# Will this change to a Trainium2 kernel pass its check?

The kernel runs 3 model parts in a row (retnet, t5enc, opt) on the 8 cores of one Trainium2 chip. It is written with Tile and Bass and kept as a source tree under src/, which a build step joins into one file. The check builds it, runs it in the instruction-level simulator with the race detector on, and compares the outputs with a reference. The source before the change passes.

## The change

~~~diff
--- a/src/common/exchange.py
+++ b/src/common/exchange.py
@@ -67,10 +67,11 @@
         halves = [buf[:, side].rearrange("p q f -> p (q f)") for side in range(2)]
         self.send(lambda rank: [(1, halves[0], halves[1], sem, ANY)])
         return self.arrive(sem, [ANY], [buf[:, 1]])
-    def scatter(self, buf, src, part, sem, read):
+    def scatter(self, buf, src, part, sem, read=None):
         pairs = lambda rank, x: (src[:, (rank ^ x) // 2, part], buf[:, x // 2 - 1, part])
         self.send(lambda rank: [(x, *pairs(rank, x), sem, mask) for x, mask in SWAP.items()], read=read)
-        self.has_read(read, SWAP.values(), [src[:, :, part]])
+        if read is not None:
+            self.has_read(read, SWAP.values(), [src[:, :, part]])
         return self.arrive(sem, SWAP.values(), [buf[:, :, part]])
     def to_rank0(self, buf, src):
         sem = self.take()
--- a/src/common/hw.py
+++ b/src/common/hw.py
@@ -1,6 +1,7 @@
 from concourse import mybir
 P = 128
 CORES = 8
+PAIRS = CORES // 2
 D = 2048
 OWN = D // CORES
 KT = D // P
@@ -15,4 +16,5 @@
 ENG = mybir.EngineType
 GROUPS = [list(range(CORES))]
 BY_RANK = ("core_a", "core_b", "hbm")
+BY_PAIR = ("core_a", "core_b")
 
--- /dev/null
+++ b/src/common/partial.py
@@ -0,0 +1,33 @@
+from concourse import bass
+from src.common.hw import ALU, F32, PAIRS, P
+from src.common.pe import Sum
+def half_of_pair(L, slot):
+    return L.ids.of("sync", ("half", slot), lambda rank: rank % 2 if slot == 0 else 1 - rank % 2)
+def own_pair(L):
+    return L.ids.of("vector", "pair", lambda rank: rank // 2)
+def parity_columns(L, src, slot, **sizes):
+    cut = src.rearrange("(s p j) (q b n) -> s b p j q n", s=2, p=P, q=PAIRS, b=2)
+    parity = half_of_pair(L, 0)
+    one = cut[bass.ds(half_of_pair(L, slot), 1), bass.ds(parity, 1)]
+    return one.rearrange("s b p j q n -> p (s b j) q n")
+class PartialSum:
+    def __init__(self, L, name, n, pair, at):
+        self.L, self.n = L, n
+        self.sums = [Sum(L, name, [P, PAIRS, P], 2 * n, lambda k, i=i: pair(k, i), at) for i in range(2)]
+    def run(self):
+        for _ in range(2):
+            for one in self.sums:
+                one.run(self.n)
+    def leave(self, out, own):
+        nc, pair = self.L.nc, own_pair(self.L)
+        for i, one in enumerate(self.sums):
+            nc.scalar.copy(out[:, :, i, :], one.ps[:])
+            mine = one.ps[:, bass.ds(pair, 1), :].rearrange("p q f -> p (q f)")
+            half = own[:, i * P : (i + 1) * P]
+            nc.vector.tensor_tensor(out=half, in0=mine, in1=half, op=ALU.add)
+def add_parts(nc, out, own, parts):
+    part = lambda x: parts[:, x].rearrange("p i f -> p (i f)")
+    for x in range(2):
+        nc.vector.tensor_tensor(out=own, in0=own, in1=part(x), op=ALU.add)
+    return nc.vector.tensor_tensor(out=out, in0=own, in1=part(2), op=ALU.add)
+
--- a/src/retnet/attention.py
+++ b/src/retnet/attention.py
@@ -36,13 +36,12 @@
     L.mixg[b] = mix = L.tile("mixg", [P, DV])
     L.nc.scalar.activation(mix[:], L.mix_ps[b][:], ACT.Identity, scale=rstd[:], bias=shift[:])
     L.nc.vector.tensor_tensor(out=mix[:], in0=mix[:], in1=L.sg[b][:], op=ALU.mult)
-def turn_rows(L, src, name, slot=None):
-    ps = turned(L, columns_of(src, NE))
-    out = L.tile(name, [P, NE, P], slot=slot)
-    L.nc.vector.tensor_copy(out=out[:], in_=ps[:])
-    return out
+def turn_rows(L, out, src, at="any"):
+    ps = turned(L, columns_of(src, NE), at)
+    L.nc.vector.tensor_copy(out=out, in_=ps[:])
 def turn_mix(L, b):
-    L.mixT[b] = turn_rows(L, L.mixg[b], "mixT")
+    L.mixT[b] = L.tile("mixT", [P, NE, P])
+    turn_rows(L, L.mixT[b][:], L.mixg[b])
 def share_mix(L, b):
     L.mix_block.gather((slots(L.mr[b][:]), rows(L.mixT[b][:])))
 
--- a/src/retnet/config.py
+++ b/src/retnet/config.py
@@ -1,4 +1,4 @@
-from src.common.hw import BY_RANK, P, PAIR
+from src.common.hw import BY_PAIR, BY_RANK, P, PAIR
 T, H, DK, DV = 768, 8, 256, 512
 NB = T // P
 NJ = PAIR
@@ -11,6 +11,6 @@
 X1_WORDS = NJ * P + 2
 EARLY = (0, 1)
 def input_shard_spec():
-    columns = {name: (None, BY_RANK) for name in ("w_q", "w_k", "w_v", "w_g", "w_o", "w_up", "w_down")}
-    return columns | {"g_m": (BY_RANK,), "log_decay": (BY_RANK,)}
+    columns = {name: (None, BY_RANK) for name in ("w_q", "w_k", "w_v", "w_g", "w_o", "w_up")}
+    return columns | {"w_down": (BY_PAIR, None), "g_m": (BY_RANK,), "log_decay": (BY_RANK,)}
 
--- a/src/retnet/ffn.py
+++ b/src/retnet/ffn.py
@@ -1,9 +1,10 @@
-from src.common.exchange import rows, slots
-from src.common.hw import ACT, ALU, AXIS, BF, CORES, F32, OWN, P
+from src.common.exchange import rows
+from src.common.hw import ACT, AXIS, BF, CORES, F32, P, PAIRS
 from src.common.norms import mean_square, rsqrt_pow
-from src.common.pe import Sum, product, times_rows
+from src.common.partial import PartialSum, add_parts
+from src.common.pe import product, times_rows
 from src.retnet.attention import turn_rows
-from src.retnet.config import DV, EPS_RMS, NB, NE, NJ
+from src.retnet.config import DV, EPS_RMS, NE, NJ
 def second_rms(L, b):
     nc = L.nc
     ss, mse = (L.tile(n, [P, 1], F32) for n in ("ss2", "mse2"))
@@ -14,36 +15,26 @@
     rsqrt_pow(nc, L.rs2[b][:], mse[:], L.minus_half)
 def up_proj(L, b):
     x1 = lambda c, j: L.x1r[b][:, c, j * P : (j + 1) * P].bitcast(BF)
-    L.u_ps[b] = product(L, "u", [P, DV], [(x1(c, j), L.wup[:, c, j, :]) for c in range(CORES) for j in range(NJ)])
+    pairs = [(x1(c, j), L.wup[:, c, j, :]) for c in range(CORES) for j in range(NJ)]
+    L.u_ps[b] = product(L, "u", [P, DV], pairs, "up")
 def gelu(L, b):
     L.hid[b] = L.tile("hid", [P, DV])
     times_rows(L.nc, L.hid[b][:], L.u_ps[b][:], L.rs2[b][:], ACT.Gelu_apprx_tanh)
 def turn_hid(L, b):
-    L.hidT[b] = turn_rows(L, L.hid[b], "hidT", slot=b)
+    turn_rows(L, L.hr[b][:, 0], L.hid[b], "hidden")
 def share_hid(L, b):
-    n = NE // 2
-    for js in (slice(0, n), slice(n, NE)) if b == NB - 1 else (slice(0, NE),):
-        L.hidden_rows = L.ffn_block.gather((slots(L.hr[b][:, :, js]), rows(L.hidT[b][:, js])))
-def _down(L, b, cols):
-    tiles = [(c, j) for js in (range(NE // 2), range(NE // 2, NE)) for c in range(CORES) for j in js]
-    pair = lambda c, j: (L.hr[b][:, c, j, :], L.wdn[c][:, j, cols])
-    return Sum(L, "d", [P, cols.stop - cols.start], len(tiles), lambda i: pair(*tiles[i]), "out")
+    own, sibling = (rows(L.hr[b][:, slot]) for slot in range(2))
+    L.hidden_rows = L.ffn_block.pair(sibling, own, L.ffn_block.take())
 def down_proj(L, b):
-    cols = slice(0, OWN)
-    total = _down(L, b, cols)
+    pair = lambda k, i: (L.hr[b][:, k // NE, k % NE, :], L.wdn[k][:, :, i * P : (i + 1) * P])
+    total = PartialSum(L, "d", NE, pair, "out")
     total.run()
-    finish(L, b, total.ps, cols)
-def last_down_proj(L, b):
-    halves = [slice(0, OWN // 2), slice(OWN // 2, OWN)]
-    sums = [_down(L, b, cols) for cols in halves]
-    for one in sums:
-        one.run(one.n // 2)
-    for one, cols in zip(sums, halves):
-        one.run()
-        finish(L, b, one.ps, cols)
-def finish(L, b, ps, cols):
-    L.nc.vector.tensor_tensor(out=L.next.own(b)[:, cols], in0=ps[:], in1=L.x1[b][:, cols], op=ALU.add)
-    L.next.give(L.rows_block, b, cols.start, cols.stop)
+    y = L.tile("yp", [P, PAIRS, 2, P])
+    total.leave(y, L.x1[b])
+    L.ffn_block.scatter(L.parts[b], y, slice(0, 2), L.ffn_block.take())
+def finish(L, b):
+    add_parts(L.nc, L.next.own(b), L.x1[b][:], L.parts[b])
+    L.next.give(L.rows_block, b)
 def store(L, b):
     L.output.store(b, L.next.landing(b))
 
--- a/src/retnet/loads.py
+++ b/src/retnet/loads.py
@@ -1,5 +1,6 @@
 import concourse.bass as bass
-from src.common.hw import CORES, OWN, P
+from src.common.hw import CORES, OWN, P, PAIRS
+from src.common.partial import parity_columns
 from src.common.stream import Load, Pieces
 from src.retnet.config import DV, FIRST, H, NE, NJ
 ON_SP = "xa g0 v0 xb g1 v1 x1 g2 v2 g3 v3 x2 g4 v4 g5 v5 x3 g6 v6 g7 v7 cos sin q0 k0 q1 k1"
@@ -35,14 +36,16 @@
 def load_later(L):
     L.wo = L.tile("wo", [P, H, NE, OWN])
     L.wup = L.tile("wup", [P, CORES, NJ, DV])
-    quarters = [*L.tiles("wdn", [P, 2, NE, OWN]), L.tile("wdn3", [P, 2, NE, OWN])]
-    L.wdn = Pieces({2 * i: tile for i, tile in enumerate(quarters)})
+    quarters = [*L.tiles("wdn", [P, NE // 2, PAIRS, OWN]), L.tile("wdn3", [P, NE // 2, PAIRS, OWN])]
+    L.wdn = Pieces({NE // 2 * i: tile for i, tile in enumerate(quarters)})
     w_o = L.ins["w_o"].rearrange("(h p j) n -> p h j n", p=P, j=NE)
     w_up = L.ins["w_up"].rearrange("(c p j) n -> p c j n", p=P, j=NJ)
-    w_down = L.ins["w_down"].rearrange("(i c p j) n -> i p c j n", i=4, p=P, j=NE)
+    def w_down(i):
+        src = parity_columns(L, L.ins["w_down"], i // 2)
+        return Load(f"w_down{i}", quarters[i], quarters[i][:], src[:, i % 2 * 2 : i % 2 * 2 + 2])
     L.stream.load(
-        Load("w_o", L.wo, L.wo[:], w_o), Load("w_up", L.wup, L.wup[:], w_up),
-        *(Load(f"w_down{i}", quarters[i], quarters[i][:], w_down[i]) for i in (3, 0, 1, 2)), after=[L.sent_xt])
+        Load("w_o", L.wo, L.wo[:], w_o), Load("w_up", L.wup, L.wup[:], w_up), *map(w_down, (3, 0, 1, 2)),
+        after=[L.sent_xt])
 def first_columns(part):
     return slice(2 * part * OWN, 2 * (part + 1) * OWN)
 assert len(FIRST) == 3, "the x parts cover three blocks"
--- a/src/retnet/plan.py
+++ b/src/retnet/plan.py
@@ -1,6 +1,6 @@
 from src.common.arena import lay, plan
 from src.common.floor import CONSTANTS, R1, R3, R7
-from src.common.hw import CORES, KT, OWN, P
+from src.common.hw import CORES, D, KT, OWN, P
 from src.retnet.config import DK, DV, FIRST, H, LATER_WORDS, NB, NE, NJ, X1_WORDS
 BLOCK_T = 2 * KT * P
 MIX = 2 * H * NE * P
@@ -20,22 +20,21 @@
     lay(VALUES, ("V", 2 * DV, NB), ("qk", 8 * P, NB)),
     lay(VALUES, ("x1r", X1, 3)),
     lay(TURNED, ("xT", BLOCK_T, len(FIRST)), ("xall", 2 * CORES * LATER_WORDS)),
-    lay(TURNED, ("wdn", BLOCK_T, 3)),
+    lay(TURNED, ("wdn", BLOCK_T, 3), ("yp", 2 * D // 2, 2)),
     lay(TURNED + 4 * BLOCK_T + 2048, ("x1", 4 * OWN, NB - 2)),
     lay(PROJ,
         ("wq", 2 * KT * DK), ("wk", 2 * KT * DK), ("wv", 2 * KT * DV), ("wg", 2 * KT * DV),
         ("turn", 2 * NB * P, 2), ("rope", 8 * P, 4)),
-    lay(PROJ, ("hr", MIX, NB), ("x1r5", X1), ("hid", 2 * DV, 2)),
+    lay(PROJ, ("hr", 4 * DV, NB), ("parts", 6 * OWN, NB), ("x1r5", X1), ("hid", 2 * DV, 2)),
     lay(LATE,
         ("pT", 2 * NB * P, 2), ("mixg", 2 * DV, 2), *((name, 32, 2) for name in SCALARS),
         ("gaT", 64), ("own_cols", 32), ("sums", 64), ("ss", 32), ("ss_later", 32), ("mse", 32)),
     lay(R7, ("x1r_early", X1, 2), ("xs", 2 * NB * OWN), ("wdn3", BLOCK_T), ("x1_early", 4 * OWN, 2)),
     lay(R7 + 17472, ("fade", 4 * NB * P), ("sg", 2 * DV, 3)),
-    lay(R7 + 17472, ("hidT", 2 * DV, NB)),
     lay(R7 + 23616,
         ("mixT", 2 * DV, 4), ("x1s", 2 * X1_WORDS, 3), ("x1b", 2 * OWN, 2), ("x1junk", 2 * OWN),
         ("rs", 32), ("rv", 32), ("leps", 32), ("mse16", 32)),
     within=(0, CONSTANTS),
 )
-SETS = {"any": tuple(range(8)), "out": (0, 1, 2, 3)}
+SETS = {"any": tuple(range(8)), "out": (0, 1, 2, 3), "up": (4, 5), "hidden": (6, 7)}
 
--- a/src/retnet/steps.py
+++ b/src/retnet/steps.py
@@ -1,4 +1,5 @@
-from src.common.hw import CORES, P, U16
+from src.common.hw import CORES, P, PAIRS, U16
+from src.common.partial import own_pair
 from src.common.program import Layer
 from src.common.steps import chain
 from src.retnet import attention, ffn, outproj, project, start
@@ -13,12 +14,12 @@
 qk5 gate4 M4 rope5 O0 v5 V5 X0 O1 s5 fade5 g5 G5 X1
 pv5 ln5 o2 gate5 r2 T5 close
 """
-FFN = "open_ffn m5 O3 X2 U0 X3 O4 H0 U1 X4 O5 t1 X5 h1 close"
-LAST = "open_rows U2 U3 H2 U4 H3 U5 H4 D0 H5"
+FFN = "open_ffn m5 O3 X2 U0 X3 O4 H0 U1 X4 O5 X5 close"
+LAST = "open_rows U2 H1 D0 U3 H2 D1 F0 U4 H3 D2 F1 U5 H4 D3 F2"
 class RetNet(Layer):
     def __init__(self, program):
         super().__init__(program, "retnet", 0, PLACES, SETS)
-        by_block = "v_ps g_ps qk_ps qk V sg st_ps pT mix_ps ln mixg mixT o_ps x1 x1b x1s x1r rs2 u_ps hid hidT d_ps"
+        by_block = "v_ps g_ps qk_ps qk V sg st_ps pT mix_ps ln mixg mixT o_ps x1 x1b x1s x1r rs2 u_ps hid"
         for name in by_block.split():
             setattr(self, name, {})
 def begin(L):
@@ -30,16 +31,18 @@
     attention.fade_table(L)
     L.exchange.close()
 def open_mix(L):
+    own_pair(L)
     L.mr = L.tiles("mr", [P, H, NE, P])
     L.x1r.update(zip(EARLY, L.tiles("x1r_early", [P, CORES, X1_WORDS], U16)))
     L.mix_block = L.exchange.open([*L.mr, *L.x1r.values()], sems=NB + len(EARLY), stream="mix")
 def open_ffn(L):
     later = [*L.tiles("x1r", [P, CORES, X1_WORDS], U16), L.tile("x1r5", [P, CORES, X1_WORDS], U16)]
     L.x1r.update(zip(range(len(EARLY), NB), later))
-    L.hr = L.tiles("hr", [P, CORES, NE, P])
-    L.ffn_block = L.exchange.open([*later, *L.hr], sems=len(later) + NB + 1, stream="ffn")
+    L.hr = L.tiles("hr", [P, 2, NE, P])
+    L.parts = L.tiles("parts", [P, PAIRS - 1, 2, P])
+    L.ffn_block = L.exchange.open([*later, *L.hr, *L.parts], sems=len(later) + 2 * NB, stream="ffn")
 def open_rows(L):
-    L.rows_block = L.exchange.open(L.next.tiles, sems=NB + 1, stream="rows")
+    L.rows_block = L.exchange.open(L.next.tiles, sems=NB, stream="rows")
 def close(L):
     L.exchange.close()
 STEPS = {
@@ -53,8 +56,6 @@
     "T": attention.turn_mix, "m": attention.share_mix, "M": chain(attention.turn_mix, attention.share_mix),
     "o": outproj.project_mix, "r": outproj.residual, "O": chain(outproj.project_mix, outproj.residual),
     "X": outproj.send_x1, "U": chain(ffn.second_rms, ffn.up_proj, ffn.gelu),
-    "t": ffn.turn_hid, "h": ffn.share_hid, "H": chain(ffn.turn_hid, ffn.share_hid),
-    "D": ffn.down_proj, "E": ffn.last_down_proj, "S": ffn.store,
-    "hold": lambda L: L.stream.hold(L.hidden_rows),
+    "H": chain(ffn.turn_hid, ffn.share_hid), "D": ffn.down_proj, "F": ffn.finish, "S": ffn.store,
 }
 
--- a/src/schedule.py
+++ b/src/schedule.py
@@ -7,12 +7,12 @@
 from src.t5enc import plan as t5enc_plan
 from src.t5enc import steps as t5enc
 RETNET_TO_T5ENC = (
-    ("retnet", "hold"), ("t5enc", "load_attention"), ("retnet", "D1 D2 D3 D4"), ("t5enc", "gains x0"),
-    ("retnet", "E5 close"), ("t5enc", "x1 x2 kp0,0 r0 ke0,0 q0,0 k1,0 q1,0 x3"), ("retnet", "S0 S1 S2 S3"),
-    ("t5enc", "x4 x5"), ("retnet", "S4 S5"), ("t5enc", "load_out load_ffn kp0,1 r1 ke0,1 open_first"),
+    ("t5enc", "load_bias load_up gains x0"), ("retnet", "H5 D4 F3"), ("t5enc", "x1"), ("retnet", "D5 F4"),
+    ("t5enc", "x2 kp0,0 r0 ke0,0"), ("retnet", "F5 close S0 S1 S2 S3"), ("t5enc", "q0,0 x3 k1,0 q1,0 x4 x5"),
+    ("retnet", "S4 S5"), ("t5enc", "load_gate load_out kp0,1 r1 ke0,1"),
 )
 keep_apart(
-    retnet_plan.PLACES, "hr wdn wdn3 x1 x1_early hidT",
+    retnet_plan.PLACES, "hr parts yp wdn wdn3 x1 x1_early",
     t5enc_plan.PLACES, "x xs xT wk wq wv Z kT qT v junk ones flip gv gv2 gT gT2 ms rstd hi lo")
 banks_apart(retnet_plan.SETS, "out", t5enc_plan.SETS, "turned acc")
 T5ENC_TO_OPT = (
@@ -26,7 +26,7 @@
     "rows xn_full w0 h m mix hid stats res1 bias mask eps bn mv rstd first_gb first_gb32 vrow vcol own_gb own_gb32")
 banks_apart(t5enc_plan.SETS, "down", opt_plan.SETS, "acc t")
 ORDER = (
-    ("retnet", "begin"), ("retnet", retnet.ATTENTION), ("retnet", retnet.FFN),
+    ("retnet", "begin"), ("retnet", retnet.ATTENTION), ("t5enc", "load_kqv"), ("retnet", retnet.FFN),
     ("t5enc", "tiles load_gains"), ("retnet", retnet.LAST),
     *RETNET_TO_T5ENC,
     ("t5enc", t5enc.ATTENTION), ("t5enc", t5enc.FFN),
--- a/src/t5enc/ffn.py
+++ b/src/t5enc/ffn.py
@@ -5,7 +5,7 @@
     for part in parts or (0, 1):
         if part == 0:
             weights = {"g": L.wg, "u": L.wu}[which]
-            pair = lambda m, r: (weights[2 * r + m][:, j::FT], L.x1all[half][:, m, r, :])
+            pair = lambda m, r: (weights[:, 2 * r + m, j::FT], L.x1all[half][:, m, r, :])
             bank = 2 * j % 4 + "gu".index(which)
             L.gu[half, j, which] = Sum(L, which, [P, HALF], 2 * CORES, lambda i: pair(*divmod(i, CORES)), bank)
         L.gu[half, j, which].run(CORES)
--- a/src/t5enc/loads.py
+++ b/src/t5enc/loads.py
@@ -1,6 +1,6 @@
 import concourse.bass as bass
 from src.common.hw import CORES, KT, OWN, P
-from src.common.stream import Load, Pieces
+from src.common.stream import Load
 from src.t5enc.config import FT, T, ZW
 def _projection(L, name):
     tile = L.tile(name.replace("_", ""), [P, KT, OWN])
@@ -16,26 +16,26 @@
     L.stream.load(
         Load("g_a", L.gv, L.gv[:], L.ins["g_a"][:].rearrange("(a n) -> a n", n=P)),
         Load("g_m", L.gv2, L.gv2[:], L.ins["g_m"][:].rearrange("(a n) -> a n", a=1)))
-def load_attention(L):
+def load_kqv(L):
+    L.stream.load(_projection(L, "w_k"), _projection(L, "w_q"), _projection(L, "w_v"))
+def load_bias(L):
     L.Z = L.tiles("Z", [P, ZW])
-    L.stream.load(
-        _projection(L, "w_k"), _projection(L, "w_q"), _bias_window(L, 0), _bias_window(L, 1),
-        _projection(L, "w_v"), _bias_window(L, 2), _bias_window(L, 3))
+    L.stream.load(*(_bias_window(L, h) for h in range(4)))
 def load_output_weights(L):
     L.wo = L.tile("wo", [P, KT, OWN])
     L.stream.load(Load("w_o", L.wo, L.wo[:], L.ins["w_o"][:, :].rearrange("(i p) n -> p i n", p=P)))
 def _hidden_rows(L, name):
     return L.ins[name][:, :].rearrange("(r p m) n -> p r (m n)", p=P, m=2)
-def load_ffn(L):
-    wg, wu, L.wu_late = (L.tile(name, [P, n, FT * P]) for name, n in (("wg", KT), ("wu", 12), ("wu_late", 4)))
-    L.wg, L.wu = Pieces({0: wg}), Pieces({0: wu, 12: L.wu_late})
-    parts = [("w_gate", wg, 0, 4), ("w_gate", wg, 4, 8), ("w_up", wu, 0, 4), ("w_up", wu, 4, 6)]
-    rows = lambda tile: tile[:].rearrange("p (r m) n -> p r (m n)", m=2)
+def _load_hidden(L, name, place):
+    tile = L.tile(place, [P, KT, FT * P])
+    setattr(L, place, tile)
+    rows = tile[:].rearrange("p (r m) n -> p r (m n)", m=2)
     L.stream.load(*(
-        Load(f"{name}{a}", tile, rows(tile)[:, a:b], _hidden_rows(L, name)[:, a:b]) for name, tile, a, b in parts))
-def load_last_up(L):
-    late = L.wu_late[:].rearrange("p (r m) n -> p r (m n)", m=2)
-    L.stream.load(Load("w_up2", L.wu_late, late, _hidden_rows(L, "w_up")[:, 6:8, :]), after=[L.mixed])
+        Load(f"{name}{a}", tile, rows[:, a : a + 4], _hidden_rows(L, name)[:, a : a + 4]) for a in (0, 4)))
+def load_up(L):
+    _load_hidden(L, "w_up", "wu")
+def load_gate(L):
+    _load_hidden(L, "w_gate", "wg")
 def load_down(L):
     L.wd = L.tile("wd", [P, CORES * FT, OWN])
     src = L.ins["w_down"][:, :].rearrange("(r p j) n -> p r (j n)", p=P, j=FT)
--- a/src/t5enc/plan.py
+++ b/src/t5enc/plan.py
@@ -4,6 +4,7 @@
 from src.t5enc.config import FT, HALF, PAIRS, T, TT, ZW
 ALL_HALF = 2 * CORES * HALF
 ROWS = 2 * D
+PROJ = R5 + 20480
 OWNED = R7 + 8256
 PLACES = plan(
     lay(R1, ("x", TT * ROWS)),
@@ -11,14 +12,15 @@
     lay(R1, ("hidall1", ALL_HALF, FT - 1)),
     lay(R2, ("xT", 2 * KT * T)),
     lay(R2, ("wd", 2 * CORES * FT * OWN), ("x1all1", 2 * ALL_HALF)),
-    lay(R3, ("wk", 2 * KT * OWN), ("wq", 2 * KT * OWN), ("wv", 2 * KT * OWN)),
-    lay(R3 + 8192, ("gs", 4 * HALF, 2), ("us", 4 * HALF, 2), ("ge", 4 * HALF, 2), ("hid", 2 * HALF, 4)),
+    lay(R3, ("wu", 2 * KT * FT * P)),
     lay(R4,
         ("kT", 2 * PAIRS * T), ("qT", 2 * PAIRS * T), ("v", 2 * TT * OWN), ("Z", 2 * ZW, 4),
         ("SB", 4 * T, 3), ("P", 2 * T, 4), ("PT", 4 * TT * HALF, 2)),
     lay(R4, ("hidall0", ALL_HALF, FT)),
     lay(R4 + 45056, ("Rh", 4 * T), ("hidall1_last", ALL_HALF)),
-    lay(R5, ("wg", 2 * KT * FT * P), ("wu", 2 * 12 * FT * P), ("wu_late", 2 * 4 * FT * P)),
+    lay(R5, ("wg", 2 * KT * FT * P)),
+    lay(PROJ, ("wk", 2 * KT * OWN), ("wq", 2 * KT * OWN), ("wv", 2 * KT * OWN)),
+    lay(PROJ, ("gs", 4 * HALF, 2), ("us", 4 * HALF, 2), ("ge", 4 * HALF, 2), ("hid", 2 * HALF, 4)),
     lay(R6, ("x1all0", 2 * ALL_HALF)),
     lay(R7, ("junk", ROWS)),
     lay(R7, ("wo", 2 * KT * OWN)),
--- a/src/t5enc/steps.py
+++ b/src/t5enc/steps.py
@@ -8,8 +8,8 @@
 from src.t5enc.plan import PLACES, SETS
 ATTENTION = """
 addk1,1 addv0 addv1 addv2 addv3 addv4 addv5 addq0,1
-u0,3.2 u1,3.2 u2,4.2 u3,4.2 u4,1.8 u5 drain t4 mix0,0
-addq1,1 n5 s6 b6 fill0.8 t5 e6 fill0.8 mix1,0 last_up
+u0,3.2 u1,3.2 u2,4.2 u3,4.2 u4,1.8 open_first u5 drain t4 mix0,0
+addq1,1 n5 s6 b6 fill0.8 t5 e6 fill0.8 mix1,0
 s7 b7 e7 n6 drain u8 u9
 o0,0,0 o0,0,1 X0,0 u10 o0,1,0 o0,1,1 X0,1 u11 ss0,6 mix0,1 t10 n11
 """
@@ -25,13 +25,13 @@
     def __init__(self, program):
         super().__init__(program, "t5enc", 1, PLACES, SETS)
         self.fill = Fillers()
+        self.u = attention.units(self)
         self.early, self.PT, self.y1, self.sq, self.gu = {}, {}, {}, {}, {}
     def inlet(self):
         self.x = self.tile("x", [P, CORES, TT, OWN])
         self.xs = self.tile("xs", [P, TT, OWN])
         return HandOver([self.x], lambda b: self.x[:, :, b, :], lambda b: self.xs[:, b, :])
 def open_first(L):
-    L.u = attention.units(L)
     L.mixown = L.tile("mix", [P, PAIRS, T])
     L.mixall = L.tiles("mixall", [P, PAIRS, CORES, HALF])
     L.x1g, L.x1res = (L.tile(name, [P, 2, T]) for name in ("x1g", "x1res"))
@@ -55,9 +55,9 @@
 STEPS = {
     "open_first": open_first, "open_second": open_second, "open_hidden": open_hidden, "open_rows": open_rows,
     "close": lambda L: L.exchange.close(),
-    "tiles": start.start_tiles, "load_gains": loads.load_gains, "load_attention": loads.load_attention,
-    "load_out": loads.load_output_weights, "load_ffn": loads.load_ffn, "last_up": loads.load_last_up,
-    "load_down": loads.load_down,
+    "tiles": start.start_tiles, "load_gains": loads.load_gains, "load_kqv": loads.load_kqv,
+    "load_bias": loads.load_bias, "load_out": loads.load_output_weights, "load_up": loads.load_up,
+    "load_gate": loads.load_gate, "load_down": loads.load_down,
     "gains": start.turn_gains, "x": start.take, "r": start.statistics,
     "k": lambda L, pair, h: now(L, qkv.project_kq(L, "k", pair, h)),
     "q": lambda L, pair, h: now(L, qkv.project_kq(L, "q", pair, h)),
~~~

## Review

No result precedes this one. The change rewrites the retnet down projection as pair-wise partial sums, moves t5enc weights between regions, and makes the read argument of scatter optional. This read asks how open and close in src/common/exchange.py size the semaphores and end a block.

~~~text
$ cat -n src/common/exchange.py | sed -n '80,140p'
80	            else:
81	                others = range(1, CORES)
82	                self.arrive(sem, [engines_to(x) for x in others], [buf[:, x] for x in others])
83	class Exchange:
84	    def __init__(self, tc):
85	        self.tc, self.guard, self.block, self.begun = tc, None, None, False
86	        self.counted, self.blocks = {}, []
87	    def open(self, outs, sems, stream=None, readers=0):
88	        assert self.guard is None, "close the block before"
89	        asked = sems if self.begun else RING
90	        self.begun = True
91	        self.guard = self.tc.collective(
92	            replica_groups=GROUPS, shared_outs=[t[:] for t in outs], sems=asked, stream=stream)
93	        cc = self.guard.__enter__()
94	        self.block = Block(self.tc, cc, list(cc.sems[asked - sems :]), readers, self.counted)
95	        self.blocks.append(self.block)
96	        return self.block
97	    def close(self):
98	        self.guard.__exit__(None, None, None)
99	        self.guard = None
100	    def finish(self):
101	        for block in self.blocks:
102	            block.settle()
103	            assert not block.free, "a block asked for more semaphores than it used"
~~~

The placement question stands. This read asks where t5enc tiles lie before the change, so that the moved wu, wk, wq, wv, gs, us, ge and hid can be computed.

~~~text
$ cat -n src/t5enc/plan.py | sed -n '1,45p'
1	from src.common.arena import lay, plan
2	from src.common.floor import CONSTANTS, R1, R2, R3, R4, R5, R6, R7
3	from src.common.hw import CORES, D, KT, OWN, P
4	from src.t5enc.config import FT, HALF, PAIRS, T, TT, ZW
5	ALL_HALF = 2 * CORES * HALF
6	ROWS = 2 * D
7	OWNED = R7 + 8256
8	PLACES = plan(
9	    lay(R1, ("x", TT * ROWS)),
10	    lay(R1, ("mixall", PAIRS * ALL_HALF, 2)),
11	    lay(R1, ("hidall1", ALL_HALF, FT - 1)),
12	    lay(R2, ("xT", 2 * KT * T)),
13	    lay(R2, ("wd", 2 * CORES * FT * OWN), ("x1all1", 2 * ALL_HALF)),
14	    lay(R3, ("wk", 2 * KT * OWN), ("wq", 2 * KT * OWN), ("wv", 2 * KT * OWN)),
15	    lay(R3 + 8192, ("gs", 4 * HALF, 2), ("us", 4 * HALF, 2), ("ge", 4 * HALF, 2), ("hid", 2 * HALF, 4)),
16	    lay(R4,
17	        ("kT", 2 * PAIRS * T), ("qT", 2 * PAIRS * T), ("v", 2 * TT * OWN), ("Z", 2 * ZW, 4),
18	        ("SB", 4 * T, 3), ("P", 2 * T, 4), ("PT", 4 * TT * HALF, 2)),
19	    lay(R4, ("hidall0", ALL_HALF, FT)),
20	    lay(R4 + 45056, ("Rh", 4 * T), ("hidall1_last", ALL_HALF)),
21	    lay(R5, ("wg", 2 * KT * FT * P), ("wu", 2 * 12 * FT * P), ("wu_late", 2 * 4 * FT * P)),
22	    lay(R6, ("x1all0", 2 * ALL_HALF)),
23	    lay(R7, ("junk", ROWS)),
24	    lay(R7, ("wo", 2 * KT * OWN)),
25	    lay(R7 + ROWS, ("late_rows", ROWS)),
26	    lay(OWNED, ("xs", 2 * TT * OWN), ("x1res", 4 * T), ("mix", 2 * PAIRS * T), ("x1g", 4 * T), ("R", 4 * T)),
27	    lay(OWNED + 6144, ("yown", 2 * OWN, 4)),
28	    lay(OWNED + 9216, ("last_rows", ROWS // 2, 2), ("more_rows", ROWS)),
29	    lay(OWNED + 12288, ("ssall1", 4 * HALF)),
30	    lay(OWNED + 15360,
31	        ("sq", 2 * HALF, 2), ("flip", 2 * P), ("ones", 2 * P), ("gT", 4 * KT), ("gT2", 32), ("gv", 2 * P),
32	        ("gv2", 2 * OWN), ("ms", 32, 2), ("rstd", 32), ("newton", 32, 3), ("rstdh", 32), ("hi", 32, 2),
33	        ("lo", 32, 2), ("ssown", 4 * HALF), ("ssall0", 4 * HALF), ("nmax", 32, 4), ("rsum", 32, 4)),
34	    within=(0, CONSTANTS),
35	)
36	SETS = {"acc": (7, 6), "turned": (4, 5), "R": (3, 2), "down": (5, 6)}
~~~

The placement question needs the region bases. This read asks what bytes R1 to R7 in src/common/floor.py start at and what CONSTANTS holds.

~~~text
$ cat -n src/common/floor.py | sed -n '1,40p'
1	R1 = 0
2	R2 = 24576
3	R3 = 49152
4	R4 = 73728
5	R5 = 128000
6	R6 = 168960
7	R7 = 181248
8	CONSTANTS = 212544
~~~

The placement question also needs the rules of lay, plan, keep_apart and banks_apart. This read asks what src/common/arena.py checks and whether a failed check refuses the build.

~~~text
$ cat -n src/common/arena.py | sed -n '1,80p'
1	from math import prod
2	from typing import NamedTuple
3	import concourse.bass as bass
4	from concourse import mybir
5	from src.common.hw import BF, F32
6	SBUF_BYTES = 212832
7	BANKS, BANK_BYTES = 8, 2048
8	GRAIN = 32
9	class Place(NamedTuple):
10	    at: int
11	    size: int
12	    slots: int
13	def lay(at, *rows):
14	    places = {}
15	    for name, size, *slots in rows:
16	        size = -(-size // GRAIN) * GRAIN
17	        places[name] = Place(at, size, slots[0] if slots else 1)
18	        at += size * places[name].slots
19	    return places
20	def plan(*floors, within=(0, SBUF_BYTES)):
21	    table = {}
22	    for floor in floors:
23	        clash = table.keys() & floor.keys()
24	        assert not clash, f"placed twice: {sorted(clash)}"
25	        table |= floor
26	    for name, p in table.items():
27	        assert within[0] <= p.at and p.at + p.size * p.slots <= within[1], f"{name} is outside of {within}"
28	    return table
29	def keep_apart(held, held_names, early, early_names):
30	    for old in held_names.split():
31	        for new in early_names.split():
32	            a, b = held[old], early[new]
33	            apart = a.at + a.size * a.slots <= b.at or b.at + b.size * b.slots <= a.at
34	            assert apart, f"{new} is filled while {old} is held"
35	def banks_apart(held, held_sets, early, early_sets):
36	    taken = {bank for name in held_sets.split() for bank in held[name]}
37	    for name in early_sets.split():
38	        assert not taken & {*early[name]}, f"{name} shares banks with {held_sets}"
39	class Arena:
40	    def __init__(self, tc, stack):
41	        self.sbuf = stack.enter_context(tc.tile_pool(name="arena", bufs=1))
42	        self.psum = stack.enter_context(tc.tile_pool(name="banks", bufs=1, space=bass.MemoryType.PSUM))
43	        self.serial = 0
44	    def label(self, name):
45	        self.serial += 1
46	        return f"{name}_{self.serial}"
47	    def window(self, places, sets=None):
48	        return Window(self, places, sets or {})
49	class Window:
50	    def __init__(self, arena, places, sets):
51	        self.arena, self.places, self.sets = arena, places, sets
52	        self.turns = dict.fromkeys([*places, *sets], 0)
53	    def tile(self, name, shape, dtype=BF, slot=None, skip=0):
54	        place = self.places[name]
55	        size = prod(shape[1:]) * mybir.dt.size(dtype) + skip
56	        assert size <= place.size, f"{name}: {size} bytes do not fit in {place.size}"
57	        if slot is None:
58	            slot = self.turns[name] % place.slots
59	            self.turns[name] += 1
60	        assert 0 <= slot < place.slots, f"{name} has no slot {slot}"
61	        label = self.arena.label(name)
62	        return self.arena.sbuf.tile(shape, dtype, name=label, tag=label, offset=place.at + slot * place.size + skip)
63	    def tiles(self, name, shape, dtype=BF):
64	        return [self.tile(name, shape, dtype, slot=i) for i in range(self.places[name].slots)]
65	    def bank(self, name, shape, dtype=F32, at="any"):
66	        if isinstance(at, str):
67	            banks, turn = self.sets[at], self.turns[at]
68	            self.turns[at] += 1
69	            at = banks[turn % len(banks)]
70	        banks = -(-prod(shape[1:]) * mybir.dt.size(dtype) // BANK_BYTES)
71	        assert 0 <= at <= BANKS - banks, f"{name} reaches behind the last bank"
72	        label = self.arena.label(f"ps_{name}")
73	        return self.arena.psum.tile(shape, dtype, name=label, tag=label, offset=at * BANK_BYTES)
~~~

Computed: t5enc wv moves to 164864..173056 and x1all0 stays at 168960..181248. Hazards: wv under x1all0 after open_first; engine of half_of_pair in loads; bank reuse. This read asks what open_first allocates and how units run.

~~~text
$ cat -n src/t5enc/steps.py | sed -n '1,80p'
1	from src.common.handover import HandOver
2	from src.common.hw import CORES, F32, OWN, P
3	from src.common.program import Layer
4	from src.common.steps import Fillers
5	from src.t5enc import attention, ffn, loads, outproj, qkv, start
6	from src.t5enc.config import FT, HALF, PAIRS, T, TT
7	from src.t5enc.down import down, late_rows
8	from src.t5enc.plan import PLACES, SETS
9	ATTENTION = """
10	addk1,1 addv0 addv1 addv2 addv3 addv4 addv5 addq0,1
11	u0,3.2 u1,3.2 u2,4.2 u3,4.2 u4,1.8 u5 drain t4 mix0,0
12	addq1,1 n5 s6 b6 fill0.8 t5 e6 fill0.8 mix1,0 last_up
13	s7 b7 e7 n6 drain u8 u9
14	o0,0,0 o0,0,1 X0,0 u10 o0,1,0 o0,1,1 X0,1 u11 ss0,6 mix0,1 t10 n11
15	"""
16	FFN = """
17	gate0,0,0 gate0,1,0 t11 up0,0,0 mix1,1 up0,1,0 chain0,7 close
18	open_second gate0,0,1 load_down up0,0,1 gate0,1,1 up0,1,1 spread0,4 hid0,0 hid0,1
19	o1,0,0 o1,0,1 X1,0 o1,1,0 o1,1,1 X1,1 gate0,2,0 up0,2,0 ss1,4 close
20	open_hidden gate0,2,1 up0,2,1 hid0,2 gate0,3 up0,3 hid0,3 gate0,4 up0,4 hid0,4
21	gate1,0 chain1,7 up1,0 spread1,4 hid1,0 gate1,1 up1,1 hid1,1 gate1,2 up1,2 hid1,2 gate1,3 up1,3 hid1,3 close
22	"""
23	LAST = "open_rows gate1,4 up1,4 hid1,4 hold_hidden"
24	class T5Encoder(Layer):
25	    def __init__(self, program):
26	        super().__init__(program, "t5enc", 1, PLACES, SETS)
27	        self.fill = Fillers()
28	        self.early, self.PT, self.y1, self.sq, self.gu = {}, {}, {}, {}, {}
29	    def inlet(self):
30	        self.x = self.tile("x", [P, CORES, TT, OWN])
31	        self.xs = self.tile("xs", [P, TT, OWN])
32	        return HandOver([self.x], lambda b: self.x[:, :, b, :], lambda b: self.xs[:, b, :])
33	def open_first(L):
34	    L.u = attention.units(L)
35	    L.mixown = L.tile("mix", [P, PAIRS, T])
36	    L.mixall = L.tiles("mixall", [P, PAIRS, CORES, HALF])
37	    L.x1g, L.x1res = (L.tile(name, [P, 2, T]) for name in ("x1g", "x1res"))
38	    L.x1all = [L.tile("x1all0", [P, 2, CORES, HALF])]
39	    L.ssall = [L.tile("ssall0", [CORES, 2, HALF])]
40	    L.exchange.open([*L.mixall, L.x1all[0], L.ssall[0]], sems=7)
41	def open_second(L):
42	    L.Rh = L.tile("Rh", [P, T], F32)
43	    places = [[("hidall0", j) for j in range(FT)], [("hidall1", j) for j in range(FT - 1)] + [("hidall1_last", 0)]]
44	    L.hidall = [[L.tile(name, [P, CORES, HALF], slot=j) for name, j in half] for half in places]
45	    L.x1all.append(L.tile("x1all1", [P, 2, CORES, HALF]))
46	    L.ssall.append(L.tile("ssall1", [CORES, 2, HALF]))
47	    L.hidden_block = L.exchange.open([*L.hidall[0][:2], L.x1all[1], L.ssall[1]], sems=5)
48	def open_hidden(L):
49	    L.hidden_block = L.exchange.open(L.hidall[0][2:] + L.hidall[1], sems=8, stream="hidden")
50	def open_rows(L):
51	    L.rows_block = L.exchange.open([*L.next.tiles, *late_rows(L)], sems=7, stream="rows")
52	def now(L, chunks):
53	    for _, emit in chunks:
54	        emit()
55	STEPS = {
56	    "open_first": open_first, "open_second": open_second, "open_hidden": open_hidden, "open_rows": open_rows,
57	    "close": lambda L: L.exchange.close(),
58	    "tiles": start.start_tiles, "load_gains": loads.load_gains, "load_attention": loads.load_attention,
59	    "load_out": loads.load_output_weights, "load_ffn": loads.load_ffn, "last_up": loads.load_last_up,
60	    "load_down": loads.load_down,
61	    "gains": start.turn_gains, "x": start.take, "r": start.statistics,
62	    "k": lambda L, pair, h: now(L, qkv.project_kq(L, "k", pair, h)),
63	    "q": lambda L, pair, h: now(L, qkv.project_kq(L, "q", pair, h)),
64	    "kp": qkv.multiply_k, "ke": qkv.finish_k,
65	    "addk": lambda L, pair, h: L.fill.add(qkv.project_kq(L, "k", pair, h)),
66	    "addq": lambda L, pair, h: L.fill.add(qkv.project_kq(L, "q", pair, h)),
67	    "addv": lambda L, tt: L.fill.add(qkv.project_v(L, tt)),
68	    "fill": lambda L, budget: L.fill.run(budget), "drain": lambda L: L.fill.drain(),
69	    "u": attention.unit_step, "s": lambda L, i: L.u[i].scores(), "b": lambda L, i: L.u[i].bias_max(),
70	    "e": lambda L, i: L.u[i].exp(), "n": lambda L, i: L.u[i].normalize(), "t": lambda L, i: L.u[i].transpose(),
71	    "mix": attention.mix, "o": outproj.project_mix, "X": outproj.finish_x1, "ss": outproj.square_sums,
72	    "chain": outproj.rstd_chain, "spread": outproj.rstd_spread,
73	    "gate": ffn.gate, "up": ffn.up, "hid": ffn.hidden, "D": down,
74	    "hold_hidden": lambda L: L.stream.hold(L.hidden_rows), "hold_rows": lambda L: L.stream.hold(L.next.arrival),
75	}
~~~

The same wv question stands. This read asks what attention.units in src/t5enc/attention.py builds and reads, since the change moves its call from open_first into the constructor and lets u0 to u4 run ahead of open_first.

~~~text
$ cat -n src/t5enc/attention.py | sed -n '1,80p'
1	from src.common.attention import exponentials, half, negate_and_shift, normalize, pair_mix, pair_scores
2	from src.common.hw import BF, F32, I32, P
3	from src.t5enc.config import E, HALF, PAIRS, T, TH, TT
4	class Unit:
5	    def __init__(self, L, index, side, pair, col):
6	        self.L, self.index, self.side, self.pair, self.col = L, index, side, pair, col
7	        self.tt = side * TH + col
8	    def scores(self):
9	        L = self.L
10	        self.S = [L.bank("S", [P, 2, 512], F32, 2 * a) for a in range(2)]
11	        for c in range(2):
12	            keys = L.kT[:, self.pair, c * HALF : (c + 1) * HALF]
13	            pair_scores(L.nc, [S[:, c, 0:HALF] for S in self.S], L.qT[:, self.pair, self.tt, :], keys)
14	    def bias_max(self):
15	        L = self.L
16	        self.neg, self.nmax = [], []
17	        lo = (TT - 1 - self.tt) * P
18	        cut = lambda ap: ap.rearrange("p (c r) -> p c r", c=2)
19	        for a in range(2):
20	            neg, nmax = L.tile("SB", [P, T], F32), L.tile("nmax", [P, 1], F32)
21	            bias = cut(L.Z[2 * self.pair + a][:, lo : lo + T])
22	            negate_and_shift(L.nc, cut(neg[:]), nmax[:], self.S[a][:, :, 0:HALF], bias, -1.0)
23	            self.neg.append(neg)
24	            self.nmax.append(nmax)
25	    def exp(self):
26	        L = self.L
27	        self.P, self.sums = [], []
28	        for a in range(2):
29	            p, rsum = L.tile("P", [P, T]), L.tile("rsum", [P, 1], F32)
30	            exponentials(L.nc, p[:], rsum[:], self.neg[a][:], self.nmax[a][:])
31	            self.P.append(p)
32	            self.sums.append(rsum)
33	    def normalize(self):
34	        for p, sums in zip(self.P, self.sums):
35	            normalize(self.L.nc, p[:], sums[:])
36	    def transpose(self):
37	        L, nc = self.L, self.L.nc
38	        if self.col == 0:
39	            L.PT[self.pair, self.side] = L.tile("PT", [P, 2, TT, HALF], slot=self.pair)
40	        banks = [L.bank("PT", [P, 2, TT, E], BF, 4 + g) for g in range(2)]
41	        for a in range(2):
42	            for rt in range(TT):
43	                for g in range(2):
44	                    probs = self.P[a][half(g), rt * P : (rt + 1) * P]
45	                    nc.tensor.transpose(banks[g][:, a, rt, :], probs, L.flip[half(g), half(1 - g)])
46	        for g in range(2):
47	            first = self.col * P + E * (1 - g)
48	            dst = L.PT[self.pair, self.side][:, :, :, first : first + E]
49	            nc.scalar.copy(dst.bitcast(I32), banks[g][:].bitcast(I32))
50	def units(L):
51	    order = [(h, p, c) for h in range(2) for p in range(PAIRS) for c in range(TH)]
52	    return [Unit(L, i, *which) for i, which in enumerate(order)]
53	def unit_step(L, i, budget=0.0):
54	    L.u[i].scores()
55	    if i >= 2:
56	        L.u[i - 2].transpose()
57	    L.u[i].bias_max()
58	    L.u[i].exp()
59	    if i >= 1:
60	        L.u[i - 1].normalize()
61	    L.fill.run(budget)
62	def mix(L, pair, side):
63	    acc = L.bank("mix", [P, HALF], F32, "acc")
64	    pair_mix(L.nc, acc, L.v, L.PT[pair, side], pair, range(TT))
65	    own = L.mixown[:, pair, side * HALF : (side + 1) * HALF]
66	    L.nc.vector.tensor_copy(own, acc[:])
67	    L.mixed = L.exchange.block.gather((L.mixall[side][:, pair], own))
~~~

The load queue question is open: which engine issues a bulk load, since half_of_pair takes its register from sync. This read asks that of src/common/stream.py, and how Pieces indexes a tile and how after and hold order the queue.

~~~text
$ cat -n src/common/stream.py | sed -n '1,80p'
1	from contextlib import contextmanager
2	from itertools import groupby
3	from typing import NamedTuple
4	from src.common.order import after_all
5	LANES = {"bulk": 12, "paced": 3, "pool": 2}
6	LANDED = 16
7	class Load(NamedTuple):
8	    name: str
9	    tile: object
10	    out: object
11	    src: object
12	    queue: str = "sync"
13	class Pieces:
14	    def __init__(self, tiles=None):
15	        self.tiles = tiles or {}
16	    def __getitem__(self, k):
17	        first = max(n for n in self.tiles if n <= k)
18	        return self.tiles[first][:, k - first]
19	class Batch:
20	    def __init__(self, stream, lane, done):
21	        self.stream, self.lane, self.done = stream, lane, done
22	        self.counts, self.landed = {}, {}
23	    def issue(self, load):
24	        queue = getattr(self.stream.nc, load.queue)
25	        sem = self.stream.next_semaphore("pool" if load.queue == "gpsimd" else self.lane)
26	        count = self.counts.get(sem, 0)
27	        if count:
28	            queue.wait_ge(sem, count)
29	        queue.dma_start(out=load.out, in_=load.src).then_inc(sem, LANDED)
30	        self.counts[sem] = count + LANDED
31	        self.landed[load.name] = sem, self.counts[sem]
32	        self.done.setdefault(self.landed[load.name], []).extend([] if load.tile is None else [load.tile])
33	    def wait(self, engine, name):
34	        engine.wait_ge(*self.landed[name])
35	class Stream:
36	    def __init__(self, tc):
37	        self.tc, self.nc = tc, tc.nc
38	        self.rings = {lane: [tc.alloc_semaphore(f"{lane}{i}") for i in range(n)] for lane, n in LANES.items()}
39	        self.turns = dict.fromkeys(LANES, 0)
40	        self.held, self.counted = [], {}
41	    def hold(self, *instructions):
42	        self.held += instructions
43	    def next_semaphore(self, lane):
44	        ring, turn = self.rings[lane], self.turns[lane]
45	        self.turns[lane] += 1
46	        return ring[turn % len(ring)]
47	    @contextmanager
48	    def section(self, name, done=None, lane="bulk"):
49	        done = {} if done is None else done
50	        with self.tc.tile_critical(name=name, done=done) as marker:
51	            batch = Batch(self, lane, done)
52	            batch.marker = marker
53	            yield batch
54	        self.counted |= dict.fromkeys((sem.num for sem in batch.counts), marker)
55	    def load(self, *loads, lane="bulk", after=()):
56	        for _, group in groupby(loads, key=lambda one: id(one.tile)):
57	            group = list(group)
58	            with self.section(f"load_{group[0].name}", lane=lane) as batch:
59	                for one in group:
60	                    batch.issue(one)
61	            held, self.held, after = [*after, *self.held], [], ()
62	            after_all(self.tc, batch.marker, held, "held back for the exchanges beside it")
63	        return batch.marker
~~~

The wv filler question needs the projections themselves. This read asks in src/t5enc/qkv.py how addv, addq and addk units read wv, wq and wk and in how many pieces each is cut.

~~~text
$ cat -n src/t5enc/qkv.py | sed -n '1,80p'
1	from src.common.hw import ALU, KT, OWN, P
2	from src.common.pe import Sum, times_rows
3	from src.t5enc.config import HALF, TH
4	def _sum_kq(L, which, pair, h):
5	    weights = {"k": L.wk, "q": L.wq}[which]
6	    cols = slice(h * HALF, (h + 1) * HALF)
7	    mine = slice(pair * P, (pair + 1) * P)
8	    return Sum(L, which, [P, HALF], KT, lambda kt: (weights[:, kt, mine], L.xT[:, kt, cols]), "acc")
9	def _evacuate(L, which, ps, pair, h):
10	    {"k": _evacuate_k, "q": _evacuate_q}[which](L, ps, pair, h)
11	def project_kq(L, which, pair, h):
12	    return _sum_kq(L, which, pair, h).chunks(4, 0.79, lambda ps: _evacuate(L, which, ps, pair, h))
13	def multiply_k(L, pair, h):
14	    L.early[pair, h] = _sum_kq(L, "k", pair, h)
15	    L.early[pair, h].run()
16	def finish_k(L, pair, h):
17	    _evacuate(L, "k", L.early[pair, h].ps, pair, h)
18	def _evacuate_k(L, ps, pair, h):
19	    cols = slice(h * HALF, (h + 1) * HALF)
20	    L.nc.vector.tensor_tensor(out=L.kT[:, pair, cols], in0=ps[:], in1=L.R[:, cols], op=ALU.mult)
21	def _evacuate_q(L, ps, pair, h):
22	    L.nc.vector.scalar_tensor_tensor(
23	        out=L.qT[:, pair, h * TH : (h + 1) * TH, ::-1], in0=ps[:].rearrange("p (a b) -> p a b", b=P), scalar=0.125,
24	        in1=L.R[:, h * HALF : (h + 1) * HALF].rearrange("p (a b) -> p a b", b=P), op0=ALU.mult, op1=ALU.mult)
25	def project_v(L, tt):
26	    total = Sum(L, "v", [P, OWN], KT, lambda kt: (L.xT[:, kt, tt * P : (tt + 1) * P], L.wv[:, kt, :]), "acc")
27	    return total.chunks(4, 0.52, lambda ps: times_rows(L.nc, L.v[:, tt, :], ps[:], L.rstd[:, tt : tt + 1]))
~~~

open_first in t5enc steps allocates x1all0; a Unit in attention.py is built with the layer and its indexes and allocates no tile then, and stream.py line 12 makes sync the default queue of a load, the engine that half_of_pair names. The wv filler question remains: this read asks how Fillers.run spends its budget in src/common/steps.py.

~~~text
$ cat -n src/common/steps.py | sed -n '1,70p'
1	import re
2	def parse(word):
3	    name, numbers = re.fullmatch(r"([A-Za-z_]+)([\d.,]*)", word).groups()
4	    return name, [float(n) if "." in n else int(n) for n in numbers.split(",") if n]
5	def run(layer, order, steps):
6	    for word in order.split():
7	        name, numbers = parse(word)
8	        steps[name](layer, *numbers)
9	def chain(*steps):
10	    def each(layer, *numbers):
11	        for step in steps:
12	            step(layer, *numbers)
13	    return each
14	class Fillers:
15	    def __init__(self):
16	        self.queue = []
17	    def add(self, chunks):
18	        self.queue.extend(chunks)
19	    def run(self, budget):
20	        while self.queue and budget > 0.2:
21	            cost, emit = self.queue.pop(0)
22	            emit()
23	            budget -= cost
24	    def drain(self):
25	        self.run(1e9)
26	        assert not self.queue
~~~

The wv filler question also needs the size of a chunk. This read asks how Sum.chunks and Sum.run in src/common/pe.py cut and cost the sixteen products.

~~~text
$ cat -n src/common/pe.py | sed -n '1,80p'
1	from src.common.hw import ACT, ALU, BF, F32, P
2	def accumulate(nc, out, pairs, first=True, last=True):
3	    pairs = list(pairs)
4	    for i, (weights, moving) in enumerate(pairs):
5	        one = nc.tensor.matmul(out, weights, moving, start=first and i == 0, stop=last and i == len(pairs) - 1)
6	    return one
7	def product(layer, name, shape, pairs, at="any"):
8	    ps = layer.bank(name, shape, F32, at)
9	    layer.last_mm = accumulate(layer.nc, ps[:], pairs)
10	    return ps
11	class Sum:
12	    def __init__(self, layer, name, shape, n, pair, at="any", ends=True):
13	        self.layer, self.bank = layer, lambda: layer.bank(name, shape, F32, at)
14	        self.n, self.pair, self.ends = n, pair, ends
15	        self.done, self.ps = 0, None
16	    def open(self):
17	        if self.ps is None:
18	            self.ps = self.bank()
19	        return self.ps
20	    def run(self, count=None):
21	        self.open()
22	        end = self.n if count is None else self.done + count
23	        pairs = map(self.pair, range(self.done, end))
24	        one = accumulate(self.layer.nc, self.ps[:], pairs, self.done == 0, self.ends and end == self.n)
25	        self.done, self.layer.last_mm = end, one
26	        return one
27	    def chunks(self, count, cost, finish):
28	        def emit():
29	            self.run(count)
30	            if self.done == self.n:
31	                finish(self.ps)
32	        return [(cost, emit)] * (self.n // count)
33	def warm_up(nc, out, zeros, n):
34	    for _ in range(n):
35	        nc.tensor.matmul(out, zeros[:, 0:P], zeros[:], start=True, stop=True)
36	def turn(nc, out, pieces, ident):
37	    for i, src in enumerate(pieces):
38	        n, m = src.shape
39	        one = nc.tensor.transpose(out[0:m, i, 0:n], src, ident[0:n, 0:n])
40	    return one
41	def turned(layer, pieces, at="any"):
42	    ps = layer.bank("turned", [P, len(pieces), P], BF, at)
43	    turn(layer.nc, ps, pieces, layer.ident)
44	    return ps
45	def columns_of(rows, n):
46	    return [rows[:, j::n] for j in range(n)]
47	def vector_columns(layer, name, rows, at):
48	    pieces = [rows[:]] if rows.shape[0] > 1 else columns_of(rows, rows.shape[1] // P)
49	    n = max(rows.shape[0], len(pieces))
50	    ps = layer.bank(name, [P, n, 2] if len(pieces) > 1 else [P, 1, n], BF, at)
51	    out = layer.tile(name, [P, n], F32)
52	    if len(pieces) > 1:
53	        for i, src in enumerate(pieces):
54	            layer.nc.tensor.transpose(ps[:, i, 0:1], src, layer.ident[0:1, 0:1])
55	        layer.nc.vector.tensor_copy(out[:], ps[:, :, 0])
56	    else:
57	        layer.nc.tensor.transpose(ps[:, 0, :], pieces[0], layer.ident[0:n, 0:n])
58	        layer.nc.vector.tensor_copy(out[:], ps[:, 0, :])
59	    return out
60	def times_gains(nc, out, ps, gains):
61	    shape = [P, ps.shape[1], ps.shape[2]]
62	    return nc.vector.tensor_tensor(out=out, in0=ps, in1=gains.unsqueeze(2).to_broadcast(shape), op=ALU.mult)
63	def gains_and_bias(nc, out, ps, gain, bias, on_act=False):
64	    if on_act:
65	        return nc.scalar.activation(out, ps, ACT.Identity, bias=bias, scale=gain)
66	    return nc.vector.tensor_scalar(out, ps, gain, bias, ALU.mult, ALU.add)
67	def times_rows(nc, out, ps, factor, function=ACT.Copy):
68	    return nc.scalar.activation(out, ps, function, scale=factor)
~~~

Fillers emit while budget exceeds 0.2: u0 takes 4 k chunks at 0.79, u1 6, u2 and u3 8 each and u4 2 v chunks at 0.52, that is 6+8+8+2=24=6*4, so wv is spent before open_first. This search asks what the documentation pages say of shared_outs, semaphores of collectives, and streams.

~~~text
$ grep -rnE 'shared_outs|sems=|stream=|wait_inc|block_collective|remote_dma_fused' docs
(library or docs, not printed)
~~~

The documentation search pointed to docs 02-tile.md. t5enc x1all1 starts at 45056: 24576+20480=45056, plus 12288 ends at 57344. New wu fills 49152..69632, so 8192 bytes collide while up1 needs both. This search asks how Tile treats a tile used after another takes its bytes.

~~~text
$ grep -rnE 'offset=|[Dd]eadlock|stale|last use|after (its|the) (slot|release)|released (tile|slot)|implicit|waits for (the )?(old|earlier|previous) tile|cycle' docs/trainium-docs/programming-models/02-tile.md
(library or docs, not printed)
~~~

The search of 02-tile.md (lines 48 and 62) shows, for tiles placed with offset=, that the first write of one is held back until earlier-written tiles on those bytes are used up, and that a single instruction whose source and output are two tiles on shared bytes ends the compile in a deadlock. That closes the wu question as firing. This hands in the forecast: does the check end in a deadlock?

## Verdict

1. The change moves t5enc wu from R5 to R3 = 49152, size 2*16*5*128 = 20480, hence 49152..69632. FT = 5 and HALF = 384 were inferred from region sizes and step names.
2. x1all1 stays behind wd: 24576 + 2*8*5*256 = 45056, size 2*2*8*2*384/2 = 12288, hence 45056..57344. It shares 8192 bytes with wu. Before, the gs row began at R3+8192 = 57344, just behind x1all1, and wk, which lay under x1all1, was likely finished.
3. open_second allocates x1all1 and lists it in shared_outs. The up steps for half 1 (up1,0 to up1,4) follow, and ffn.py pairs wu with x1all[1] in one product.
4. By 02-tile.md line 48 the first write of x1all1 waits for the last use of wu, which is likely up1,4; that product needs x1all1. The waits form a cycle, and the keep_apart lists do not compare wu with x1all1, so it likely ends as a deadlock at build.
5. Closed: wv under x1all0, since u0 to u4 emit 24 v chunks before open_first; w_down register and queue are both sync (stream.py line 12).
6. Open but weighed less: merging of one-element axes in parity_columns, and the exact bank turns.

Forecast: deadlock.

## The check

~~~text
tile_stack_retnet_t5enc_opt.py: 51 modules, 2369 lines
E   concourse.bass_interp.DeadlockException: Deadlock detected!
E   Tile w0_675_5592 (needed by I-17101, InstRemoteWaitInc from src/common/stream.py:50) is waiting for a slot of tag 'w0_675' (without tag= or offset=, a tile's tag is its name) of pool 'arena' (bufs=1); live tiles on the bytes of that tag's free slots: wg_343_3948.
E   Tile x1all1_547_4967 (needed by I-4969, InstRemoteDMABroadcastHostgenTriggerAnt from src/common/exchange.py:94) is waiting for a slot of tag 'x1all1_547' (without tag= or offset=, a tile's tag is its name) of pool 'arena' (bufs=1); live tiles on the bytes of that tag's free slots: wu_305_3250.
E   Tile hid_582_5233 (needed by I-5234, InstTensorTensor from src/t5enc/ffn.py:24) is waiting for a slot of tag 'hid_582' (without tag= or offset=, a tile's tag is its name) of pool 'arena' (bufs=1); live tiles on the bytes of that tag's free slots: hid_554_5028.
E   If tiles on the same bytes must be live at the same time, give one of them other bytes, for example with offset= or a larger ring window.
Core 0 deadlocked waiting for tile slot w0_675_5592 (space=SB, bytes=524288, tag=Some("w0_675_arena_95")) in I-17101
Core 0 deadlocked waiting for tile slot x1all1_547_4967 (space=SB, bytes=1572864, tag=Some("x1all1_547_arena_95")) in I-4969
Core 0 deadlocked waiting for tile slot hid_582_5233 (space=SB, bytes=98304, tag=Some("hid_582_arena_95")) in I-5234
(cores stuck: [0]; every core's waits and its program are in check.log)
1 failed
~~~

## Finding the cause

The output shows x1all1 waiting for live wu, as forecast, and w0 and a later hid waiting too. The bytes 104448..118784 behind hidall0 look free once PT is spent. This read asks what opt tiles and vectors do ahead of t5enc LAST, in src/opt/steps.py.

~~~text
$ cat -n src/opt/steps.py | sed -n '1,80p'
1	from src.common.hw import CORES, P
2	from src.common.order import seen_by_sync
3	from src.opt import loads, norm, state
4	from src.opt.attention import attention
5	from src.opt.config import CHUNKS, LAYERS, READERS, WINDOWS
6	from src.opt.mlp import down, up
7	from src.opt.net import Net
8	from src.opt.outproj import out_proj
9	from src.opt.qkv import qkv
10	from src.opt.sums import combine
11	def store(L, c, n, arrived):
12	    dst = L.output.out[c * P : (c + 1) * P, :].rearrange("t (b q i f) -> t i q b f", b=2, q=CORES // 2, i=2)[:, n]
13	    src = L.h[c][:].rearrange("p s (q b) i f -> p (s q) b i f", b=2)[:, :, :, n]
14	    emit = lambda: [L.output.copy(dst[:, :, b], src[:, :, b], engine) for b, engine in enumerate(("sync", "scalar"))]
15	    L.plan.add(f"store.1.{c}.{n}", "SP", 0.6, [arrived], emit, lat=2.0)
16	def see_what_is_over(L, op):
17	    emit = lambda: seen_by_sync(L.tc, L.exchange.counted, L.stream.counted)
18	    L.plan.add("seen", "SP", 3.0, [op], emit)
19	def make_plan(L):
20	    w, prev = L.w, [None] * CHUNKS
21	    h_ready = [[]] * CHUNKS
22	    for layer in range(LAYERS):
23	        if layer:
24	            start, end = WINDOWS["qkvo", 1]
25	            for n, key in enumerate("qkvo"):
26	                window = [start + (end - start) * k / 4 for k in (n, n + 1)]
27	                w[key, layer].plan(window, L.users["prompt"])
28	        done = [qkv(L, layer, c, h_ready[c]) for c in range(CHUNKS)]
29	        w["up", layer].plan(WINDOWS["up", layer], L.users["qkvo", 0] if layer else ())
30	        mixed = [attention(L, layer, c, done) for c in range(CHUNKS)]
31	        post = [out_proj(L, layer, c, mixed[c], prev[c]) for c in range(CHUNKS)]
32	        hids = [up(L, layer, c, post[c][0]) for c in range(CHUNKS)]
33	        w["down", layer].plan(WINDOWS["down", layer], L.users["up", 0] if layer else ())
34	        if layer:
35	            see_what_is_over(L, hids[-1][0][-1])
36	        partials = [down(L, layer, c, hids[c], post[c][1]) for c in range(CHUNKS)]
37	        sums = [combine(L, layer, c, *partials[c]) for c in range(CHUNKS)]
38	        h_ready, prev = [gathered for gathered, _ in sums], [biased for _, biased in sums]
39	    for c in range(CHUNKS):
40	        for n, arrived in enumerate(sums[c][0]):
41	            store(L, c, n, arrived)
42	def open_block(L):
43	    L.block = L.exchange.open(L.received(), sems=READERS + 45, stream="opt", readers=READERS)
44	def run_plan(L):
45	    L.net = Net(L.plan, L.block)
46	    make_plan(L)
47	    L.plan.trace(L.tc)
48	def finish(L):
49	    L.exchange.finish()
50	    seen_by_sync(L.tc, L.exchange.counted, L.stream.counted)
51	STEPS = {
52	    "tiles": lambda L: L.allocate(), "consts": state.constants, "late_consts": state.late_constants,
53	    "vectors": loads.load_vectors, "columns": state.turn_vectors,
54	    **{f"w_{key}": lambda L, key=key: L.w[key, 0].load_now() for key in "qkvo"},
55	    "open": open_block, "close": lambda L: L.exchange.close(), "finish": finish,
56	    "table": lambda L: L.nc.scalar.preload_act_table_set("natural_log_exp_and_others"),
57	    "n": norm.normalize, "t": norm.turn_first, "plan": run_plan,
58	}
~~~

The same question of space stands. This read asks in the changed src/t5enc/ffn.py which steps read x1all, wu and wg and which tiles they allocate, so that the cycle and its cure can be fixed on lines.

~~~text
$ cat -n src/t5enc/ffn.py | sed -n '1,45p'
1	from src.common.hw import ACT, ALU, CORES, F32, P
2	from src.common.pe import Sum
3	from src.t5enc.config import FT, HALF
4	def _gate_or_up(L, half, j, which, parts):
5	    for part in parts or (0, 1):
6	        if part == 0:
7	            weights = {"g": L.wg, "u": L.wu}[which]
8	            pair = lambda m, r: (weights[:, 2 * r + m, j::FT], L.x1all[half][:, m, r, :])
9	            bank = 2 * j % 4 + "gu".index(which)
10	            L.gu[half, j, which] = Sum(L, which, [P, HALF], 2 * CORES, lambda i: pair(*divmod(i, CORES)), bank)
11	        L.gu[half, j, which].run(CORES)
12	def gate(L, half, j, *parts):
13	    _gate_or_up(L, half, j, "g", parts)
14	def up(L, half, j, *parts):
15	    _gate_or_up(L, half, j, "u", parts)
16	def hidden(L, half, j):
17	    nc = L.nc
18	    R = L.Rh[:, half * HALF : (half + 1) * HALF]
19	    gs, ge, us = (L.tile(name, [P, HALF], F32) for name in ("gs", "ge", "us"))
20	    nc.vector.tensor_tensor(out=gs[:], in0=L.gu[half, j, "g"].ps[:], in1=R, op=ALU.mult)
21	    nc.scalar.activation(ge[:], gs[:], ACT.Gelu_apprx_tanh)
22	    nc.vector.tensor_tensor(out=us[:], in0=L.gu[half, j, "u"].ps[:], in1=R, op=ALU.mult)
23	    hid = L.tile("hid", [P, HALF])
24	    nc.vector.tensor_tensor(out=hid[:], in0=us[:], in1=ge[:], op=ALU.mult)
25	    L.hidden_rows = L.hidden_block.gather((L.hidall[half][j][:], hid[:]))
~~~

The same question of space stands. This read asks what the changed src/t5enc/plan.py holds line by line, so that the row of x1all1 and the rows on R4 can be read in their present form.

~~~text
$ cat -n src/t5enc/plan.py | sed -n '1,40p'
1	from src.common.arena import lay, plan
2	from src.common.floor import CONSTANTS, R1, R2, R3, R4, R5, R6, R7
3	from src.common.hw import CORES, D, KT, OWN, P
4	from src.t5enc.config import FT, HALF, PAIRS, T, TT, ZW
5	ALL_HALF = 2 * CORES * HALF
6	ROWS = 2 * D
7	PROJ = R5 + 20480
8	OWNED = R7 + 8256
9	PLACES = plan(
10	    lay(R1, ("x", TT * ROWS)),
11	    lay(R1, ("mixall", PAIRS * ALL_HALF, 2)),
12	    lay(R1, ("hidall1", ALL_HALF, FT - 1)),
13	    lay(R2, ("xT", 2 * KT * T)),
14	    lay(R2, ("wd", 2 * CORES * FT * OWN), ("x1all1", 2 * ALL_HALF)),
15	    lay(R3, ("wu", 2 * KT * FT * P)),
16	    lay(R4,
17	        ("kT", 2 * PAIRS * T), ("qT", 2 * PAIRS * T), ("v", 2 * TT * OWN), ("Z", 2 * ZW, 4),
18	        ("SB", 4 * T, 3), ("P", 2 * T, 4), ("PT", 4 * TT * HALF, 2)),
19	    lay(R4, ("hidall0", ALL_HALF, FT)),
20	    lay(R4 + 45056, ("Rh", 4 * T), ("hidall1_last", ALL_HALF)),
21	    lay(R5, ("wg", 2 * KT * FT * P)),
22	    lay(PROJ, ("wk", 2 * KT * OWN), ("wq", 2 * KT * OWN), ("wv", 2 * KT * OWN)),
23	    lay(PROJ, ("gs", 4 * HALF, 2), ("us", 4 * HALF, 2), ("ge", 4 * HALF, 2), ("hid", 2 * HALF, 4)),
24	    lay(R6, ("x1all0", 2 * ALL_HALF)),
25	    lay(R7, ("junk", ROWS)),
26	    lay(R7, ("wo", 2 * KT * OWN)),
27	    lay(R7 + ROWS, ("late_rows", ROWS)),
28	    lay(OWNED, ("xs", 2 * TT * OWN), ("x1res", 4 * T), ("mix", 2 * PAIRS * T), ("x1g", 4 * T), ("R", 4 * T)),
29	    lay(OWNED + 6144, ("yown", 2 * OWN, 4)),
30	    lay(OWNED + 9216, ("last_rows", ROWS // 2, 2), ("more_rows", ROWS)),
31	    lay(OWNED + 12288, ("ssall1", 4 * HALF)),
32	    lay(OWNED + 15360,
33	        ("sq", 2 * HALF, 2), ("flip", 2 * P), ("ones", 2 * P), ("gT", 4 * KT), ("gT2", 32), ("gv", 2 * P),
34	        ("gv2", 2 * OWN), ("ms", 32, 2), ("rstd", 32), ("newton", 32, 3), ("rstdh", 32), ("hi", 32, 2),
35	        ("lo", 32, 2), ("ssown", 4 * HALF), ("ssall0", 4 * HALF), ("nmax", 32, 4), ("rsum", 32, 4)),
36	    within=(0, CONSTANTS),
37	)
38	SETS = {"acc": (7, 6), "turned": (4, 5), "R": (3, 2), "down": (5, 6)}
~~~

The same question of space stands. This search asks where src names x1all, PT, SB, hidall and the constants FT, HALF, ZW and HT, to see who else uses bytes 104448..116736 after open_second.

~~~text
$ grep -rnE 'x1all|\.PT\[|"SB"|hidall|^FT|HALF =|ZW =|HT =|HT,|CHUNKS =|^T, |^T =|TT =|READERS =|"hid"' src
src/retnet/config.py:2:T, H, DK, DV = 768, 8, 256, 512
src/retnet/plan.py:28:    lay(PROJ, ("hr", 4 * DV, NB), ("parts", 6 * OWN, NB), ("x1r5", X1), ("hid", 2 * DV, 2)),
src/retnet/ffn.py:21:    L.hid[b] = L.tile("hid", [P, DV])
src/schedule.py:25:    t5enc_plan.PLACES, "hidall1 hidall1_last wd x1res yown late_rows more_rows last_rows", opt_plan.PLACES,
src/opt/config.py:2:T = 384
src/opt/config.py:5:CHUNKS = T // P
src/opt/config.py:6:HT = HID // P
src/opt/config.py:13:READERS = 5
src/opt/mlp.py:30:    pair = lambda k, i: (L.hid[c][:, k // HT, k % HT, :], wt(k, i))
src/opt/mlp.py:31:    sums = [Sum(L, "d", [P, CORES // 2, P], 2 * HT, lambda k, i=i: pair(k, i), "acc") for i in range(2)]
src/opt/state.py:8:from src.opt.config import CHUNKS, EPS, HT, LAYERS, LOAD_SLACK, MASKED, OWN_NORMS, SLOW_LOADS, T, VECTORS
src/opt/state.py:33:        self.hid = tiles("hid", [P, 2, HT, P])
src/opt/state.py:53:        return self.h[c][:, k // HT, k % HT // 2, k % 2, :]
src/opt/plan.py:4:from src.opt.config import CHUNKS, HT, OWN_NORMS, T
src/opt/plan.py:8:    lay(R4, ("w1", REGION), ("hid", 4 * HT * P, CHUNKS)),
src/t5enc/down.py:10:    pair = lambda j, r: (L.hidall[half][j][:, r, rows], wd[:, r * FT + j, :, q0:q1])
src/t5enc/down.py:16:    done = {(summed, 1): [*L.hidall[half], L.wd, L.x1res, L.ident]}
src/t5enc/config.py:3:T = 768
src/t5enc/config.py:4:TT = T // P
src/t5enc/config.py:5:HALF = T // 2
src/t5enc/config.py:8:FT = 5
src/t5enc/config.py:9:ZW = T + (TT - 1) * P
src/t5enc/plan.py:5:ALL_HALF = 2 * CORES * HALF
src/t5enc/plan.py:12:    lay(R1, ("hidall1", ALL_HALF, FT - 1)),
src/t5enc/plan.py:14:    lay(R2, ("wd", 2 * CORES * FT * OWN), ("x1all1", 2 * ALL_HALF)),
src/t5enc/plan.py:18:        ("SB", 4 * T, 3), ("P", 2 * T, 4), ("PT", 4 * TT * HALF, 2)),
src/t5enc/plan.py:19:    lay(R4, ("hidall0", ALL_HALF, FT)),
src/t5enc/plan.py:20:    lay(R4 + 45056, ("Rh", 4 * T), ("hidall1_last", ALL_HALF)),
src/t5enc/plan.py:23:    lay(PROJ, ("gs", 4 * HALF, 2), ("us", 4 * HALF, 2), ("ge", 4 * HALF, 2), ("hid", 2 * HALF, 4)),
src/t5enc/plan.py:24:    lay(R6, ("x1all0", 2 * ALL_HALF)),
src/t5enc/steps.py:38:    L.x1all = [L.tile("x1all0", [P, 2, CORES, HALF])]
src/t5enc/steps.py:40:    L.exchange.open([*L.mixall, L.x1all[0], L.ssall[0]], sems=7)
src/t5enc/steps.py:43:    places = [[("hidall0", j) for j in range(FT)], [("hidall1", j) for j in range(FT - 1)] + [("hidall1_last", 0)]]
src/t5enc/steps.py:44:    L.hidall = [[L.tile(name, [P, CORES, HALF], slot=j) for name, j in half] for half in places]
src/t5enc/steps.py:45:    L.x1all.append(L.tile("x1all1", [P, 2, CORES, HALF]))
src/t5enc/steps.py:47:    L.hidden_block = L.exchange.open([*L.hidall[0][:2], L.x1all[1], L.ssall[1]], sems=5)
src/t5enc/steps.py:49:    L.hidden_block = L.exchange.open(L.hidall[0][2:] + L.hidall[1], sems=8, stream="hidden")
src/t5enc/steps.py:73:    "gate": ffn.gate, "up": ffn.up, "hid": ffn.hidden, "D": down,
src/t5enc/outproj.py:22:    L.exchange.block.gather((L.x1all[half][:, m, :, :], own))
src/t5enc/attention.py:20:            neg, nmax = L.tile("SB", [P, T], F32), L.tile("nmax", [P, 1], F32)
(46 lines in all)
~~~

The t5enc/config.py lines give FT=5, T=768 and ZW=768+640=1408; PT ends at 128000 and hidall0 at 73728+5*6144=104448. ATTENTION and FFN use PT last at mix1,1, ahead of open_second, so 12288 bytes from 104448 end at 116736, below Rh at 118784. Does moving x1all1 there break the cycle?

The message names x1all1 waiting for a slot on bytes that live wu holds. The change puts wu at R3: 49152 to 49152+2*16*5*128=69632. x1all1 follows wd at 24576+2*8*5*256=45056 and is 12288 bytes long, so it ends at 57344, and 8192 bytes are shared. open_second lists x1all1 in shared_outs. _gate_or_up in t5enc/ffn.py reads wu and L.x1all[1] in the same products of up1,0 to up1,4, so wu cannot be spent before x1all1 is filled. The lay(R3, ("wu", ...)) line set it off; gs used to start at R3+8192=57344, just behind x1all1. The waits of w0 for wg and of the later hid for an earlier hid are likely consequences, since wg is read with x1all1 by gate1 and the earlier hid is likely sent in the block that open_second opens.

~~~diff
--- a/src/t5enc/plan.py
+++ b/src/t5enc/plan.py
@@ -11,12 +11,12 @@
     lay(R1, ("mixall", PAIRS * ALL_HALF, 2)),
     lay(R1, ("hidall1", ALL_HALF, FT - 1)),
     lay(R2, ("xT", 2 * KT * T)),
-    lay(R2, ("wd", 2 * CORES * FT * OWN), ("x1all1", 2 * ALL_HALF)),
+    lay(R2, ("wd", 2 * CORES * FT * OWN)),
     lay(R3, ("wu", 2 * KT * FT * P)),
     lay(R4,
         ("kT", 2 * PAIRS * T), ("qT", 2 * PAIRS * T), ("v", 2 * TT * OWN), ("Z", 2 * ZW, 4),
         ("SB", 4 * T, 3), ("P", 2 * T, 4), ("PT", 4 * TT * HALF, 2)),
-    lay(R4, ("hidall0", ALL_HALF, FT)),
+    lay(R4, ("hidall0", ALL_HALF, FT), ("x1all1", 2 * ALL_HALF)),
     lay(R4 + 45056, ("Rh", 4 * T), ("hidall1_last", ALL_HALF)),
     lay(R5, ("wg", 2 * KT * FT * P)),
     lay(PROJ, ("wk", 2 * KT * OWN), ("wq", 2 * KT * OWN), ("wv", 2 * KT * OWN)),
~~~

The build likely finds no cycle any more, because x1all1 then shares bytes with spent P and PT slots and with opt tiles that are likely written after up1,4. The check likely passes; the risks still open are the merged axes in parity_columns and the fused sends after the close.

~~~text
tile_stack_retnet_t5enc_opt.py: 51 modules, 2369 lines
Relative error of output 0 in the simulator: 4.563e-03
Relative error of output 1 in the simulator: 6.275e-03
Relative error of output 2 in the simulator: 7.923e-03
1 passed
~~~

The fix was run again with one part left out at a time (lines of the changed kernel):
- src/t5enc/plan.py:14: needed; without it: E   AssertionError: placed twice: ['x1all1']
- src/t5enc/plan.py:19: needed; without it: E   KeyError: 'x1all1'

## Why

In src/t5enc/plan.py the change lays wu at bytes 49152 to 69632, while x1all1 stays at 45056 to 57344, so 8192 bytes are shared. The up1 products in src/t5enc/ffn.py read both tiles. For tiles placed with offset=, 02-tile.md line 48 holds back the first write of one until every earlier-written tile on those bytes has been used for the last time; the last use of wu itself needs x1all1. The build stopped with x1all1 waiting on live wu. Moving x1all1 behind hidall0, and nothing else, gave a pass. The waits of w0 and hid vanished with the same patch; the runs do not show separately how each arose.

In the source before and in the version that passed, wu and x1all1 had separate bytes; where they shared bytes while the same products read both, the build deadlocked.

Read before the verdict: src/common/exchange.py:80-140, src/t5enc/plan.py:1-45, src/common/floor.py:1-40, src/common/arena.py:1-80, src/t5enc/steps.py:1-80, src/t5enc/attention.py:1-80, src/common/stream.py:1-80, src/t5enc/qkv.py:1-80, src/common/steps.py:1-70, src/common/pe.py:1-80.
